# Will this change to a Trainium2 kernel pass its check?

The kernel runs 3 model parts in a row (vith, minicpm2, bitnet) on the 8 cores of one Trainium2 chip. It is written with Tile and Bass and kept as a source tree under src/, which a build step joins into one file. The check builds it, runs it in the instruction-level simulator with the race detector on, and compares the outputs with a reference. The source before the change passes.

## The change

~~~diff
--- a/src/bitnet/plan.py
+++ b/src/bitnet/plan.py
@@ -16,14 +16,14 @@
     Load("b_wu", "bitnet_w_up", "(p k) n -> p k n"),
 ]
 def plan(a):
-    a.buf("b_kn", (P, PAIRS // 4, 4, c.HD), BF16, "v_attn", "v_out")
+    a.buf("b_kn", (P, PAIRS // 4, 4, c.HD), BF16, "v_qkv", "v_out")
     a.buf("b_kT", (P, PAIRS, PAST), BF16, "v_out", "b_attn")
     a.buf("b_vn", (PAST, PAIRS, c.HD), BF16, "m_qkvB", "b_attn")
-    a.buf("b_wqkv", (P, c.TILES, Q_OWN + 2 * KV_OWN), BF16, "m_qkvA", "b_qkv")
+    a.buf("b_wqkv", (P, c.TILES, Q_OWN + 2 * KV_OWN), BF16, "v_ffnA", "b_qkv")
     a.buf("b_wo", (P, c.TILES, Q_OWN), BF16, "m_ffnB", "b_out")
-    a.buf("b_wg", (P, c.TILES, FF_OWN), BF16, "m_ffnB", "b_ffn")
+    a.buf("b_wg", (P, c.TILES, FF_OWN), BF16, "m_ffnA", "b_ffn")
     a.buf("b_wu", (P, c.TILES, FF_OWN), BF16, "b_out", "b_ffn", over="v_hidden")
-    a.buf("b_wd", (c.FF_P, CORES, c.FF_TILES, Q_OWN), BF16, "b_out", "end")
+    a.buf("b_wd", (c.FF_P, CORES, c.FF_TILES, Q_OWN), BF16, "b_attn", "end")
     a.buf("b_rope", (P, P), BF16, "start", "b_attn")
     a.buf("b_gm", (c.T, Q_OWN), BF16, "start", "b_out")
     a.buf("b_rms", (P, c.T), F32, "b_out", "b_ffn")
--- a/src/common/matmul.py
+++ b/src/common/matmul.py
@@ -3,6 +3,12 @@
     for i, (lhsT, rhs) in enumerate(pairs):
         inst = nc.tensor.matmul(out, lhsT=lhsT, rhs=rhs, start=i == 0, stop=i == last)
     return inst
+def accumulate_by(nc, out, pairs, n):
+    last = len(pairs) - 1
+    for i, (lhsT, rhs) in enumerate(pairs):
+        nc.tensor.matmul(out, lhsT=lhsT, rhs=rhs, start=i == 0, stop=i == last)
+        if i % n == n - 1 or i == last:
+            yield
 def keep_warm(k, n):
     out = k.bank("sc", (128, 512)) if n else None
     for _ in range(n):
--- a/src/common/order.py
+++ b/src/common/order.py
@@ -1,4 +1,6 @@
 def gpsimd_behind(k, value):
     touched = k.scratch((1, 1), value.dtype, "touched", 1)
     k.nc.gpsimd.tensor_copy(touched[:], value[:1, :1])
+def sync_behind(k, value):
+    k.nc.sync.keepalive_nop([k.nc.sync.lower_ap(value)])
 
--- a/src/common/stream.py
+++ b/src/common/stream.py
@@ -1,8 +1,9 @@
 from dataclasses import dataclass
 from src.common.dims import P, size
+from src.common.order import sync_behind
 RING = 8
 FULL = (RING, 512 * 1024)
-TRICKLE = 128 * 1024
+WINDOW = (RING, 256 * 1024)
 @dataclass
 class Load:
     buf: str
@@ -15,8 +16,12 @@
         self.k, self.n, self.at = k, 0, 0
         self.depth, self.piece = FULL
         self.sems = [k.tc.alloc_semaphore(f"stream{i}") for i in range(RING)]
-    def trickle(self, depth, pieces=1):
-        self.depth, self.piece, self.at = depth, pieces * TRICKLE, 0
+    def window(self, value, *fills):
+        self.depth, self.piece = WINDOW
+        sync_behind(self.k, value)
+        for fill in fills:
+            fill()
+        yield
     def fill(self, tile, copies):
         sync, self.n = self.k.nc.sync, self.n + 1
         pieces = [p for dst, src in copies for p in split(dst, src, self.piece)]
--- a/src/minicpm2/ffn.py
+++ b/src/minicpm2/ffn.py
@@ -5,20 +5,19 @@
 from src.common.matmul import accumulate
 from src.minicpm2.config import C as c
 def up(k, g):
-    nc, h, hid = k.nc, box(k, f"{g.name}0", CORES, c.TILES, g.mine), k.buf(f"m_hid{g.name}")
+    nc, h, hid, w = k.nc, box(k, f"{g.name}0", CORES, c.TILES, g.mine), k.buf(f"m_hid{g.name}"), k.buf("m_wgu")
     for f in range(c.FF_TILES):
-        acc = k.bank("mm", (c.FF_P, 2, g.tokens))
         cols = slice(f * c.FF_P, (f + 1) * c.FF_P)
-        for i in range(2):
-            w = k.buf("m_wgu")[:, i]
-            accumulate(nc, acc[:, i, :], [(w[:, m, cols], by_owner(h, m)) for m in range(c.TILES)])
-            yield
-        gate, rise = acc[:, 0, :], acc[:, 1, :]
+        gate, rise = (k.bank("mm", (c.FF_P, g.tokens)) for _ in range(2))
+        accumulate(nc, gate, [(w[:, 0, m, cols], by_owner(h, m)) for m in range(c.TILES)])
         t = k.scratch((P, g.tokens), F32, "p", 3)[: c.FF_P, :]
         nc.scalar.activation(t, gate, ACT.Tanh, scale=0.5)
         nc.vector.tensor_scalar(t, t, 0.5, 0.5, ALU.mult, ALU.add)
         nc.vector.tensor_mul(t, t, gate)
+        yield
+        accumulate(nc, rise, [(w[:, 1, m, cols], by_owner(h, m)) for m in range(c.TILES)])
         nc.vector.tensor_mul(hid[:, f, :], t, rise)
+        yield
 def run(k, g):
     yield from up(k, g)
     yield from down.partial(k, c, k.buf(f"m_hid{g.name}"), k.buf("m_wdown"), k.buf("m_wdown"), k.buf("m_part"))
--- a/src/minicpm2/plan.py
+++ b/src/minicpm2/plan.py
@@ -19,9 +19,9 @@
     a.buf("m_cs", (P, 2, 2, c.T), BF16, "start", "m_qkvB")
     a.buf("m_perm", (P, P), BF16, "start", "m_qkvB")
     a.buf("m_sign", (P, 3), F32, "start", "v_attn")
-    a.buf("m_wqkv", (P, c.TILES, Q + 2 * K), BF16, "v_attn", "m_qkvB")
+    a.buf("m_wqkv", (P, c.TILES, Q + 2 * K), BF16, "v_qkv", "m_qkvB")
     for half in range(2):
-        a.buf(f"m_wo{half}", (P, c.TILES // 2, c.D), BF16, "v_attn", "m_ffnA2")
+        a.buf(f"m_wo{half}", (P, c.TILES // 2, c.D), BF16, ("v_qkv", "v_out")[half], "m_ffnA2")
     a.buf("m_wgu", (P, 2, c.TILES, c.FF_TILES * c.FF_P), BF16, "m_qkvA", "b_attn", over="v_hidden")
     a.buf("m_wdown", (c.FF_P, c.FF_TILES, c.D), BF16, "v_ffnA", "b_attn")
     a.buf("m_qA", (P, c.T), BF16, "m_qkvA", "m_qkvB")
--- a/src/minicpm2/qkv.py
+++ b/src/minicpm2/qkv.py
@@ -1,7 +1,7 @@
 from src.common.dims import BF16, CORES, P
 from src.common.exchange import box
 from src.common.groups import in_order
-from src.common.matmul import accumulate
+from src.common.matmul import accumulate, accumulate_by
 from src.minicpm2 import rope
 from src.minicpm2.config import C as c
 from src.minicpm2.config import K, Q
@@ -21,10 +21,9 @@
 def values(k, g):
     nc, w, hg = k.nc, k.buf("m_wqkv"), box(k, f"{g.name}0", CORES, c.TILES, g.mine)
     acc = k.bank("mm", (c.HD, g.tokens))
-    accumulate(nc, acc, [(w[:, m, Q + K :], in_order(hg, m, g)) for m in range(c.TILES)])
+    yield from accumulate_by(nc, acc, [(w[:, m, Q + K :], in_order(hg, m, g)) for m in range(c.TILES)], c.TILES // 2)
     cols = k.scratch((c.HD, g.tokens), BF16, "pT", 2)
     nc.scalar.copy(cols[:], acc)
-    yield
     ps = k.bank("tr", (P, g.chunks, c.HD), BF16)
     for t in range(g.chunks):
         nc.tensor.transpose(ps[:, t, :], cols[:, t * P : (t + 1) * P], k.buf("ident")[: c.HD, : c.HD])
--- a/src/schedule.py
+++ b/src/schedule.py
@@ -44,7 +44,7 @@
     vith_to_minicpm2(k, stream, vith_middle(k, stream))
     minicpm2(k, stream)
     minicpm2_to_bitnet(k, stream)
-    bitnet(k)
+    bitnet(k, stream)
 def vith_start(k, stream):
     pid = k.nc.gpsimd.partition_id()
     v_norm_in.load(k)
@@ -77,45 +77,47 @@
 def vith_middle(k, stream):
     b_cache.load_keys(k, stream)
     stream.issue(m_plan.LOADS)
-    stream.trickle(2)
     m_plan.load_out(k, stream, 0)
     run(v_attention.run(k))
     keys, norms = b_cache.turn_keys(k), v_out_proj.normalize(k, B)
     v_ffn.fold_bias(k)
     run(limit(keys, 3))
-    run(v_out_proj.project(k, A))
+    loads = stream.window(k.buf("v_mixTA")[:, 0, :], lambda: m_plan.load_out(k, stream, 1))
+    run(weave(v_out_proj.project(k, A), (1, loads, 0)))
     run(weave(v_out_proj.normalize(k, A), *spread(v_out_proj.project(k, B), 1)))
     run(weave(limit(norms, 3), *spread(keys, 1, times=3, count=3)))
     run(keys)
     keep_warm(k, 6)
     return norms
 def vith_to_minicpm2(k, stream, norms):
-    stream.trickle(4)
-    m_plan.load_out(k, stream, 1)
-    stream.issue(m_plan.DOWN_LOADS)
-    run(weave(v_ffn.run(k, A), (1, norms, 0)))
+    down = stream.window(k.buf("v_hidA")[:, 0, :], lambda: stream.issue(m_plan.DOWN_LOADS))
+    queries = stream.window(k.buf("v_part")[:, 0, 2, :], lambda: stream.issue(b_plan.LOADS[:1]))
+    run(weave(v_ffn.run(k, A), (1, chain(norms, down), 0), (7, queries, 0)))
     first = chain(call(v_handover.finish, k, A), m_norm_in.run(k, A))
-    run(weave(v_ffn.run(k, B), (5, first, 2), *spread(first, 6)))
-    stream.trickle(5)
-    m_plan.load_hidden(k, stream)
-    stream.issue(b_plan.LOADS[:3])
-    run(v_handover.rows(k, A))
+    keys = stream.window(k.buf("v_hidB")[:, 3, :], lambda: stream.issue(b_plan.LOADS[1:3]))
+    run(weave(v_ffn.run(k, B), (4, keys, 0), (5, first, 2), *spread(first, 6)))
+    run(v_handover.turn_rows(k, A))
     keep_warm(k, 4)
-    run(m_qkv.heads(k, A), call(v_handover.finish, k, B))
+    run(m_qkv.heads(k, A))
+    run(stream.window(k.buf("m_v")[:, 0, :], lambda: m_plan.load_hidden(k, stream)))
+    v_handover.finish(k, B)
+    gpsimd_behind(k, k.buf("m_xB")[:, 0, :])
+    v_handover.send_rows(k, A)
     run(weave(m_attention.run(k, A), *spread(m_norm_in.run(k, B), 1)))
 def minicpm2(k, stream):
-    b_cache.load_values(k, stream)
-    run(v_handover.rows(k, B))
-    heads, norms, ffn = m_qkv.heads(k, B), m_out_proj.normalize(k, A), m_ffn.run(k, A)
-    run(weave(heads, (2, chain(m_out_proj.project(k, A), limit(norms, 1)), 0), (3, norms, 1), (4, norms, 0)))
-    run(weave(m_attention.run(k, B), *spread(ffn, 4)))
-    run(ffn)
+    run(v_handover.turn_rows(k, B))
+    heads, project, norms, ffn = m_qkv.heads(k, B), m_out_proj.project(k, A), m_out_proj.normalize(k, A), m_ffn.run(k, A)
+    values = stream.window(k.buf("m_mixTA")[:, 0, :], lambda: b_cache.load_values(k, stream))
+    behind = call(gpsimd_behind, k, k.buf("m_mixTA")[:, 0, :])
+    rows = chain(behind, call(v_handover.send_rows, k, B))
+    run(weave(heads, (2, chain(limit(project, 1), values, rows, project, limit(norms, 2)), 0), (4, norms, 0)))
+    store = chain(call(gpsimd_behind, k, k.buf("m_hidA")[:, 0, :]), call(v_handover.store, k))
+    gate = stream.window(k.buf("m_hidA")[:, 3, :], lambda: stream.issue(b_plan.LOADS[4:5]))
+    run(weave(m_attention.run(k, B), *spread(chain(limit(ffn, 2), store, ffn), 4)))
+    run(weave(ffn, (4, gate, 0)))
     m_ffn.send(k, A)
     run(m_out_proj.project(k, B))
-    stream.issue(b_plan.LOADS[3:5])
     run(weave(m_out_proj.normalize(k, B), *spread(call(keep_warm, k, 2), 1)))
-    gpsimd_behind(k, k.buf("m_x1B")[:, 0, :])
-    v_handover.store(k)
     keep_warm(k, 4)
     m_handover.finish(k, A)
     run(b_norm_in.run(k))
@@ -123,34 +125,36 @@
     ffn = m_ffn.run(k, B)
     run(m_handover.turn_rows(k, A))
     b_norm_in.send_rows(k)
-    run(limit(ffn, 2))
+    run(limit(ffn, 4))
     b_norm_in.in_order(k)
+    run(stream.window(k.buf("b_hT")[:, 0, :], lambda: stream.issue(b_plan.LOADS[3:4])))
     b_qkv.run(k)
     b_qkv.send(k)
     run(limit(ffn, 4))
     b_attention.turn_heads(k)
+    run(stream.window(k.buf("b_cols")[:, 0, :], lambda: b_plan.load_down(k, stream)))
     gpsimd_behind(k, k.buf("b_cols")[:, 0, :])
     m_handover.send_rows(k, A)
-    run(weave(b_attention.attend(k), *spread(ffn, 1, times=2)))
-    stream.issue(b_plan.LOADS[5:])
-    b_plan.load_down(k, stream)
+    run(b_attention.attend(k))
     b_attention.send(k)
     run(ffn)
+    m_ffn.send(k, B)
+def bitnet(k, stream):
+    b_out_proj.project(k)
+    run(stream.window(k.buf("b_mixT")[:, 0, :], lambda: stream.issue(b_plan.LOADS[5:])))
     m_handover.store(k, A)
-def bitnet(k):
-    b_out_proj.project(k)
     b_out_proj.send(k)
-    m_ffn.send(k, B)
-    keep_warm(k, 8)
+    m_handover.finish(k, B)
+    run(m_handover.turn_rows(k, B))
+    keep_warm(k, 4)
     b_out_proj.turn(k)
     b_out_proj.inverse_rms(k)
+    gpsimd_behind(k, k.buf("b_h2T")[:, 0, :])
+    m_handover.send_rows(k, B)
+    m_handover.store(k, B)
     b_ffn.up(k)
     b_ffn.send(k)
-    m_handover.finish(k, B)
-    run(m_handover.turn_rows(k, B))
-    m_handover.send_rows(k, B)
-    keep_warm(k, 8)
+    keep_warm(k, 16)
     b_ffn.down(k)
-    m_handover.store(k, B)
     b_ffn.output(k, k.outs[2])
 
--- a/src/vith/handover.py
+++ b/src/vith/handover.py
@@ -10,10 +10,10 @@
     add_scaled(k, y[:, :n, :], acc, c.Y_SCALE, x1[:])
     again = y.shape[1] - n
     add_scaled(k, y[:, n:, :], acc[:, :again, :], c.Y_SCALE, x1[:, :again, :])
-def rows(k, g):
-    out = k.buf(f"v_rows{g.name}")
-    yield from transpose.to_rows(k, out, k.buf(f"m_x{g.name}")[:, : c.TILES, :])
-    output.send_rows(k, out[:], g, "y0")
+def turn_rows(k, g):
+    yield from transpose.to_rows(k, k.buf(f"v_rows{g.name}"), k.buf(f"m_x{g.name}")[:, : c.TILES, :])
+def send_rows(k, g):
+    output.send_rows(k, k.buf(f"v_rows{g.name}")[:], g, "y0")
 def store(k):
     for g in GROUPS:
         output.store_rows(k, k.outs[0], g, "y0")
~~~

## Review

The change moves buffer lifetimes, replaces stream.trickle by stream.window and reorders src/schedule.py. Which files make up the source tree under src?

~~~text
$ wc -l src/*
    1 src/NAME
   89 src/bitnet/attention.py
   21 src/bitnet/cache.py
   13 src/bitnet/config.py
   46 src/bitnet/ffn.py
   23 src/bitnet/norm_in.py
   42 src/bitnet/out_proj.py
   51 src/bitnet/plan.py
   23 src/bitnet/qkv.py
   22 src/bitnet/rope.py
  206 src/build.py
   68 src/common/arena.py
   31 src/common/banks.py
   20 src/common/consts.py
   14 src/common/dims.py
   23 src/common/down.py
   54 src/common/exchange.py
   28 src/common/groups.py
   19 src/common/kernel.py
   19 src/common/layer.py
   11 src/common/matmul.py
   51 src/common/norms.py
    3 src/common/order.py
    9 src/common/output.py
   14 src/common/pipeline.py
   21 src/common/residual.py
   26 src/common/root.py
   63 src/common/softmax.py
   51 src/common/stream.py
   20 src/common/transpose.py
   32 src/common/vectors.py
   29 src/common/weave.py
   30 src/main.py
   22 src/minicpm2/attention.py
    4 src/minicpm2/config.py
   26 src/minicpm2/ffn.py
   14 src/minicpm2/handover.py
    8 src/minicpm2/norm_in.py
   11 src/minicpm2/out_proj.py
   50 src/minicpm2/plan.py
   31 src/minicpm2/qkv.py
   40 src/minicpm2/rope.py
  155 src/schedule.py
   23 src/vith/attention.py
    2 src/vith/config.py
   29 src/vith/ffn.py
   19 src/vith/handover.py
   60 src/vith/norm_in.py
   13 src/vith/out_proj.py
   59 src/vith/plan.py
   28 src/vith/qkv.py
 1767 total
~~~

The list shows 51 files, among them src/common/arena.py at 68 lines, src/common/stream.py and src/schedule.py. How does src/common/arena.py turn phase names into addresses, and what does the over argument do?

~~~text
$ cat -n src/common/arena.py | sed -n '1,68p'
1	import random
2	from dataclasses import dataclass
3	from src.common.dims import P, size
4	LIMIT = 189 * 1024
5	GRAIN = 64
6	ORDERS = 600
7	@dataclass
8	class Buffer:
9	    name: str
10	    shape: tuple
11	    dtype: object
12	    first: int
13	    last: int
14	    over: str = ""
15	    offset: int = -1
16	    held: int = -1
17	    @property
18	    def bytes(self):
19	        n = size(self.dtype)
20	        for d in self.shape[1:]:
21	            n *= d
22	        return -(-n // GRAIN) * GRAIN
23	    def meets(self, other):
24	        return self.first <= max(other.last, other.held) and other.first <= max(self.last, self.held)
25	def fit(order):
26	    done, offsets = [], {}
27	    for b in order:
28	        at = 0
29	        for o in sorted((o for o in done if o.meets(b)), key=lambda o: offsets[o.name]):
30	            if offsets[o.name] - at >= b.bytes:
31	                break
32	            at = max(at, offsets[o.name] + o.bytes)
33	        offsets[b.name] = at
34	        done.append(b)
35	    return offsets
36	class Arena:
37	    def __init__(self, stages):
38	        self.at = {s: i for i, s in enumerate(stages)}
39	        self.buffers, self.tiles, self.pool = {}, {}, None
40	    def buf(self, name, shape, dtype, first, last, over=""):
41	        assert name not in self.buffers and shape[0] <= P, name
42	        b = self.buffers[name] = Buffer(name, tuple(shape), dtype, self.at[first], self.at[last], over)
43	        if over:
44	            base = self.buffers[over]
45	            assert max(base.last, base.held) < b.first and b.bytes <= base.bytes, name
46	            base.held = b.last
47	    def solve(self):
48	        rng, best = random.Random(1), None
49	        for n in range(ORDERS):
50	            noise = {b.name: 1 + (0.6 * rng.random() if n else 0) for b in self.buffers.values()}
51	            order = sorted((b for b in self.buffers.values() if not b.over), key=lambda b: (-b.bytes * noise[b.name], b.first, b.name))
52	            offsets = fit(order)
53	            peak = max(offsets[b.name] + b.bytes for b in order)
54	            if best is None or peak < best[0]:
55	                best = (peak, offsets)
56	            if peak <= LIMIT:
57	                break
58	        self.peak = best[0]
59	        assert self.peak <= LIMIT, f"SBUF plan needs {self.peak} bytes"
60	        for b in self.buffers.values():
61	            b.offset = best[1][b.over or b.name]
62	    def open(self, pool):
63	        self.pool = pool
64	    def tile(self, name):
65	        if name not in self.tiles:
66	            b = self.buffers[name]
67	            self.tiles[name] = self.pool.tile(list(b.shape), b.dtype, name=name, tag=name, offset=b.offset)
68	        return self.tiles[name]
~~~

Arena.solve tries up to 600 orders, the first without noise, stops at the first that fits and asserts LIMIT of 189*1024; the over argument shares an offset under the assert at line 45. What do lines 80 to 155 of src/schedule.py order?

~~~text
$ cat -n src/schedule.py | sed -n '80,155p'
80	    stream.trickle(2)
81	    m_plan.load_out(k, stream, 0)
82	    run(v_attention.run(k))
83	    keys, norms = b_cache.turn_keys(k), v_out_proj.normalize(k, B)
84	    v_ffn.fold_bias(k)
85	    run(limit(keys, 3))
86	    run(v_out_proj.project(k, A))
87	    run(weave(v_out_proj.normalize(k, A), *spread(v_out_proj.project(k, B), 1)))
88	    run(weave(limit(norms, 3), *spread(keys, 1, times=3, count=3)))
89	    run(keys)
90	    keep_warm(k, 6)
91	    return norms
92	def vith_to_minicpm2(k, stream, norms):
93	    stream.trickle(4)
94	    m_plan.load_out(k, stream, 1)
95	    stream.issue(m_plan.DOWN_LOADS)
96	    run(weave(v_ffn.run(k, A), (1, norms, 0)))
97	    first = chain(call(v_handover.finish, k, A), m_norm_in.run(k, A))
98	    run(weave(v_ffn.run(k, B), (5, first, 2), *spread(first, 6)))
99	    stream.trickle(5)
100	    m_plan.load_hidden(k, stream)
101	    stream.issue(b_plan.LOADS[:3])
102	    run(v_handover.rows(k, A))
103	    keep_warm(k, 4)
104	    run(m_qkv.heads(k, A), call(v_handover.finish, k, B))
105	    run(weave(m_attention.run(k, A), *spread(m_norm_in.run(k, B), 1)))
106	def minicpm2(k, stream):
107	    b_cache.load_values(k, stream)
108	    run(v_handover.rows(k, B))
109	    heads, norms, ffn = m_qkv.heads(k, B), m_out_proj.normalize(k, A), m_ffn.run(k, A)
110	    run(weave(heads, (2, chain(m_out_proj.project(k, A), limit(norms, 1)), 0), (3, norms, 1), (4, norms, 0)))
111	    run(weave(m_attention.run(k, B), *spread(ffn, 4)))
112	    run(ffn)
113	    m_ffn.send(k, A)
114	    run(m_out_proj.project(k, B))
115	    stream.issue(b_plan.LOADS[3:5])
116	    run(weave(m_out_proj.normalize(k, B), *spread(call(keep_warm, k, 2), 1)))
117	    gpsimd_behind(k, k.buf("m_x1B")[:, 0, :])
118	    v_handover.store(k)
119	    keep_warm(k, 4)
120	    m_handover.finish(k, A)
121	    run(b_norm_in.run(k))
122	def minicpm2_to_bitnet(k, stream):
123	    ffn = m_ffn.run(k, B)
124	    run(m_handover.turn_rows(k, A))
125	    b_norm_in.send_rows(k)
126	    run(limit(ffn, 2))
127	    b_norm_in.in_order(k)
128	    b_qkv.run(k)
129	    b_qkv.send(k)
130	    run(limit(ffn, 4))
131	    b_attention.turn_heads(k)
132	    gpsimd_behind(k, k.buf("b_cols")[:, 0, :])
133	    m_handover.send_rows(k, A)
134	    run(weave(b_attention.attend(k), *spread(ffn, 1, times=2)))
135	    stream.issue(b_plan.LOADS[5:])
136	    b_plan.load_down(k, stream)
137	    b_attention.send(k)
138	    run(ffn)
139	    m_handover.store(k, A)
140	def bitnet(k):
141	    b_out_proj.project(k)
142	    b_out_proj.send(k)
143	    m_ffn.send(k, B)
144	    keep_warm(k, 8)
145	    b_out_proj.turn(k)
146	    b_out_proj.inverse_rms(k)
147	    b_ffn.up(k)
148	    b_ffn.send(k)
149	    m_handover.finish(k, B)
150	    run(m_handover.turn_rows(k, B))
151	    m_handover.send_rows(k, B)
152	    keep_warm(k, 8)
153	    b_ffn.down(k)
154	    m_handover.store(k, B)
155	    b_ffn.output(k, k.outs[2])
~~~

The printed change moves m_wqkv and both halves of m_wo in src/minicpm2/plan.py. Which MiniCPM2 buffers, lifetimes and loads does that file hold?

~~~text
$ cat -n src/minicpm2/plan.py | sed -n '1,50p'
1	from src.common.dims import BF16, CHUNKS, CORES, F32, P
2	from src.common.groups import GROUPS
3	from src.common.stream import Load
4	from src.minicpm2.config import C as c
5	from src.minicpm2.config import K, Q, TURNED
6	ALL = ("core_a", "core_b", "hbm")
7	SHARDS = {f"minicpm2_{n}": (None, ALL) for n in ("w_q", "w_k", "w_v", "w_gate", "w_up")}
8	SHARDS["minicpm2_w_down"] = (ALL, None)
9	VECTORS = [("minicpm2_g_a", c.TILES, P), ("minicpm2_g_m", c.TILES, P)]
10	LOADS = [
11	    Load("m_wqkv", "minicpm2_w_q", cols=(0, Q)),
12	    Load("m_wqkv", "minicpm2_w_k", cols=(Q, Q + K)),
13	    Load("m_wqkv", "minicpm2_w_v", cols=(Q + K, Q + 2 * K)),
14	]
15	DOWN_LOADS = [Load("m_wdown", "minicpm2_w_down", p=c.FF_P)]
16	PHASES = {"A": ("v_ffnB", "m_qkvA", "m_qkvB", "m_ffnA", "m_ffnB"), "B": ("m_qkvA", "m_qkvB", "m_ffnA2", "b_attn", "b_out")}
17	def plan(a):
18	    a.buf("m_cs_rows", (P, 2, CHUNKS, TURNED), BF16, "start", "v_attn")
19	    a.buf("m_cs", (P, 2, 2, c.T), BF16, "start", "m_qkvB")
20	    a.buf("m_perm", (P, P), BF16, "start", "m_qkvB")
21	    a.buf("m_sign", (P, 3), F32, "start", "v_attn")
22	    a.buf("m_wqkv", (P, c.TILES, Q + 2 * K), BF16, "v_attn", "m_qkvB")
23	    for half in range(2):
24	        a.buf(f"m_wo{half}", (P, c.TILES // 2, c.D), BF16, "v_attn", "m_ffnA2")
25	    a.buf("m_wgu", (P, 2, c.TILES, c.FF_TILES * c.FF_P), BF16, "m_qkvA", "b_attn", over="v_hidden")
26	    a.buf("m_wdown", (c.FF_P, c.FF_TILES, c.D), BF16, "v_ffnA", "b_attn")
27	    a.buf("m_qA", (P, c.T), BF16, "m_qkvA", "m_qkvB")
28	    a.buf("m_qB", (c.HD, c.T), BF16, "m_qkvA", "m_qkvB")
29	    a.buf("m_kk", (P, c.T), BF16, "m_qkvA", "m_qkvB")
30	    a.buf("m_v", (P, CHUNKS, c.HD), BF16, "m_qkvA", "m_qkvB")
31	    a.buf("m_part", (P, CORES, c.TILES, GROUPS[0].mine), BF16, "m_ffnA", "b_out")
32	    for g in GROUPS:
33	        n, (arrive, attn, out, ffn, leave) = g.mine, PHASES[g.name]
34	        a.buf(f"m_x{g.name}", (P, c.TILES, n), BF16, arrive, out)
35	        a.buf(f"m_h{g.name}", (P, c.TILES, n), BF16, arrive, attn)
36	        a.buf(f"m_mix{g.name}", (P, g.chunks, c.COLS), BF16, attn, out)
37	        a.buf(f"m_mixT{g.name}", (P, c.TILES, n), BF16, out, out)
38	        a.buf(f"m_x1{g.name}", (P, c.TILES, n), F32, out, leave)
39	        a.buf(f"m_h2{g.name}", (P, c.TILES, n), BF16, out, ffn)
40	        a.buf(f"m_hid{g.name}", (c.FF_P, c.FF_TILES, g.tokens), BF16, {"A": "m_ffnA", "B": "m_ffnB2"}[g.name], ffn)
41	        a.buf(f"m_y{g.name}", (P, c.TILES, n), BF16, leave, "b_ffn")
42	        a.buf(f"m_rows{g.name}", (n, c.D + (1024 if g is GROUPS[0] else 0)), BF16, leave, "b_ffn")
43	def load_out(k, stream, half):
44	    tile, n = k.buf(f"m_wo{half}"), c.TILES // 2
45	    src = k.ins["minicpm2_w_o"].rearrange("(p k) n -> p k n", p=P)[:, half * n : (half + 1) * n, :]
46	    stream.fill(tile, [(tile[:], src)])
47	def load_hidden(k, stream):
48	    tile = k.buf("m_wgu")
49	    copies = [(tile[:, i], k.ins[n].rearrange("(k p) n -> p k n", p=P)) for i, n in enumerate(("minicpm2_w_gate", "minicpm2_w_up"))]
50	    stream.fill(tile, copies)
~~~

The file list gave src/common/weave.py 29 lines. When does weave start a woven entry, and what do its first and last numbers mean?

~~~text
$ cat -n src/common/weave.py | sed -n '1,29p'
1	def run(*stages):
2	    for s in stages:
3	        for _ in s:
4	            pass
5	def chain(*stages):
6	    for s in stages:
7	        yield from s
8	def call(f, *args):
9	    f(*args)
10	    yield
11	def limit(steps, n):
12	    for _ in range(n):
13	        if next(steps, "end") == "end":
14	            return
15	        yield
16	def weave(main, *script):
17	    at = {}
18	    for n, steps, count in script:
19	        at.setdefault(n, []).append((steps, count))
20	    n = 0
21	    for n, _ in enumerate(main, 1):
22	        for steps, count in at.pop(n, ()):
23	            yield from limit(steps, count or 10**6)
24	        yield
25	    for n in sorted(at):
26	        for steps, count in at[n]:
27	            yield from limit(steps, count or 10**6)
28	def spread(steps, first, every=1, times=100, count=1):
29	    return [(first + i * every, steps, count) for i in range(times)]
~~~

The weave runs entry n after main step n, count 0 meaning all. The new up asks for two mm banks of (FF_P, tokens) per feature tile in place of one. How many mm banks rotate, and how is a bank shaped?

~~~text
$ cat -n src/common/banks.py | sed -n '1,31p'
1	from concourse import bass
2	from src.common.dims import BANK_F32, F32, P
3	RINGS = {
4	    "mm": 2,
5	    "sc": 3,
6	    "tr": 1,
7	    "ac": 1,
8	    "st": 1,
9	}
10	assert sum(RINGS.values()) == 8
11	class Banks:
12	    def __init__(self, tc, stack):
13	        self.pools = {
14	            name: stack.enter_context(tc.tile_pool(name=f"psum_{name}", bufs=n, space=bass.MemoryType.PSUM))
15	            for name, n in RINGS.items()
16	        }
17	    def take(self, ring, shape, dtype=F32):
18	        return self.whole(ring, shape, dtype)[1]
19	    def whole(self, ring, shape, dtype=F32):
20	        cols = 1
21	        for d in shape[1:]:
22	            cols *= d
23	        wide = BANK_F32 if dtype == F32 else 2 * BANK_F32
24	        assert cols <= wide, shape
25	        tile = self.pools[ring].tile([P, wide], dtype, name=ring, tag=ring)
26	        v = tile[: shape[0], :cols]
27	        if len(shape) == 3:
28	            v = v.rearrange("p (a b) -> p a b", a=shape[1])
29	        elif len(shape) == 4:
30	            v = v.rearrange("p (a b c) -> p a b c", a=shape[1], b=shape[2])
31	        return tile, v
~~~

The mm ring has 2 banks, and values now yields inside an accumulation. At which steps of heads does that fall in src/minicpm2/qkv.py?

~~~text
$ cat -n src/minicpm2/qkv.py | sed -n '1,31p'
1	from src.common.dims import BF16, CORES, P
2	from src.common.exchange import box
3	from src.common.groups import in_order
4	from src.common.matmul import accumulate
5	from src.minicpm2 import rope
6	from src.minicpm2.config import C as c
7	from src.minicpm2.config import K, Q
8	def heads(k, g):
9	    nc, w, hg, kk = k.nc, k.buf("m_wqkv"), box(k, f"{g.name}0", CORES, c.TILES, g.mine), k.buf("m_kk")
10	    acc = k.bank("mm", (P, 2, g.tokens))
11	    for i in (1, 0):
12	        accumulate(nc, acc[:, i, :], [(w[:, m, i * P : (i + 1) * P], in_order(hg, m, g)) for m in range(c.TILES)])
13	        yield
14	    raw = k.scratch((P, 2, g.tokens), BF16, "pT", 2)
15	    nc.scalar.copy(raw[:], acc)
16	    yield from values(k, g)
17	    lo, hi, every = slice(0, c.HD), slice(c.HD, P), slice(0, P)
18	    outs = [(1, hi, kk[hi, g.cols]), (1, lo, k.buf("m_qB")[:, g.cols]), (0, every, k.buf("m_qA")[:, g.cols])]
19	    yield from rope.turn(k, raw[:], g, outs)
20	    nc.scalar.copy(kk[lo, g.cols], kk[hi, g.cols])
21	def values(k, g):
22	    nc, w, hg = k.nc, k.buf("m_wqkv"), box(k, f"{g.name}0", CORES, c.TILES, g.mine)
23	    acc = k.bank("mm", (c.HD, g.tokens))
24	    accumulate(nc, acc, [(w[:, m, Q + K :], in_order(hg, m, g)) for m in range(c.TILES)])
25	    cols = k.scratch((c.HD, g.tokens), BF16, "pT", 2)
26	    nc.scalar.copy(cols[:], acc)
27	    yield
28	    ps = k.bank("tr", (P, g.chunks, c.HD), BF16)
29	    for t in range(g.chunks):
30	        nc.tensor.transpose(ps[:, t, :], cols[:, t * P : (t + 1) * P], k.buf("ident")[: c.HD, : c.HD])
31	    nc.scalar.copy(k.buf("m_v")[:, g.first : g.first + g.chunks, :], ps)
~~~

m_out_proj.project is woven into heads at step 2, and the file list gave src/common/residual.py 21 lines. How many mm banks does residual.project take between its yields, and when does it first write mixT?

~~~text
$ cat -n src/common/residual.py | sed -n '1,21p'
1	from src.common import transpose
2	from src.common.dims import ALU, P
3	from src.common.matmul import accumulate
4	STEP = 3
5	def project(k, cfg, mix, weights, mixT, x, out):
6	    n_in = mix.shape[1] // P
7	    transpose.to_columns(k, mixT, mix, n_in, strided=True)
8	    yield
9	    w = [b[:, i, :] for b in weights for i in range(n_in // len(weights))]
10	    acc = k.bank("mm", (P, cfg.TILES, mix.shape[0]))
11	    for m in range(cfg.TILES):
12	        cols = slice(m * P, (m + 1) * P)
13	        accumulate(k.nc, acc[:, m, :], [(w[i][:, cols], mixT[:, i, :]) for i in range(n_in)])
14	        if m % STEP == STEP - 1:
15	            yield
16	    add_scaled(k, out, acc, cfg.Y_SCALE, x)
17	def add_scaled(k, out, y, scale, x):
18	    if scale == 1.0:
19	        k.nc.vector.tensor_add(out, y, x)
20	    else:
21	        k.nc.vector.scalar_tensor_tensor(out, y, scale, x, ALU.mult, ALU.add)
~~~

Residual.project writes mixT before its first yield; heads holds at most its own mm bank at steps 2 to 4. The new up also keeps scratch t, tag p with 3 buffers, across a yield. Does src/common/softmax.py take the same tag, and how often per step?

~~~text
$ cat -n src/common/softmax.py | sed -n '1,63p'
1	from dataclasses import dataclass
2	from src.common.dims import ACT, ALU, AX, BF16, F32, P
3	@dataclass
4	class Item:
5	    t: int
6	    h: int
7	    blocks: int
8	    scores: object = None
9	    low: object = None
10	    p: object = None
11	    pT: object = None
12	def maxima(k, it):
13	    it.low = k.scratch((P, 1), F32, "sm_low", 4)
14	    k.nc.vector.tensor_reduce(it.low[:], it.scores, AX.X, ALU.max, negate=True)
15	def exponentials(k, it, total):
16	    it.p = k.scratch((P, 512), BF16, "p", 3)
17	    k.nc.scalar.activation(it.p[:, : it.blocks * P], it.scores, ACT.Exp, bias=it.low[:], accum_out=total)
18	def turn(k, it):
19	    ps = k.bank("tr", (P, it.blocks, P), BF16)
20	    for b in range(it.blocks):
21	        k.nc.tensor.transpose(ps[:, b, :], it.p[:, b * P : (b + 1) * P], k.buf("ident")[:])
22	    it.pT = k.scratch((P, 4, P), BF16, "pT", 2)
23	    k.copy(it.pT[:, : it.blocks, :], ps)
24	def attend(k, cfg, chunks, blocks_of, scores, values, out_of, done):
25	    heads = cfg.HEADS
26	    items = [Item(t, h, blocks_of(t)) for t in chunks for h in range(heads)]
27	    rows = {t: Rows(k, cfg, out_of(t)) for t in chunks}
28	    def at(i):
29	        return items[i] if 0 <= i < len(items) else None
30	    for i in range(-2, len(items) + 2):
31	        if it := at(i + 2):
32	            it.scores = k.bank("sc", (P, it.blocks * P))
33	            scores(it, it.scores)
34	        if it := at(i + 1):
35	            maxima(k, it)
36	        if it := at(i):
37	            exponentials(k, it, rows[it.t].total(it.h))
38	        if it := at(i - 1):
39	            turn(k, it)
40	        if it := at(i - 2):
41	            rows[it.t].mix(it, values)
42	            if it.h == heads - 1:
43	                done(it.t)
44	        if i >= 0:
45	            yield
46	class Rows:
47	    def __init__(self, k, cfg, out):
48	        self.k, self.heads, self.hd, self.out = k, cfg.HEADS, cfg.HD, out
49	        self.totals = self.acc = None
50	    def total(self, h):
51	        if h == 0:
52	            self.totals = self.k.scratch((P, self.heads), F32, "sm_total", 3)
53	        return self.totals[:, h : h + 1]
54	    def mix(self, it, values):
55	        nc = self.k.nc
56	        if it.h == 0:
57	            self.acc = self.k.bank("ac", (P, self.heads, self.hd))
58	        for b in range(it.blocks):
59	            nc.tensor.matmul(self.acc[:, it.h, :], lhsT=it.pT[:, b, :], rhs=values(it, b), start=b == 0, stop=b == it.blocks - 1)
60	        if it.h == self.heads - 1:
61	            inv = self.k.scratch((P, self.heads), F32, "sm_inv", 2)
62	            nc.vector.reciprocal(inv[:], self.totals[:])
63	            nc.vector.tensor_mul(self.out, self.acc, inv[:].unsqueeze(2).broadcast_to([P, self.heads, self.hd]))
~~~

Attention takes tag p once per step, so t, p and p fill 3 buffers at most. The file list gave src/common/down.py 23 lines. At which step does partial write the slice v_part[:, 0, 2, :] that a window names?

~~~text
$ cat -n src/common/down.py | sed -n '1,23p'
1	from src.common.dims import CORES, P
2	from src.common.matmul import accumulate, fold
3	PAIR = 2
4	def partial(k, cfg, hid, w, w_tile, part):
5	    nc, tokens = k.nc, hid.shape[2]
6	    for a in range(0, cfg.TILES, PAIR):
7	        bank, acc = k.banks.whole("mm", (P, PAIR, tokens))
8	        out = part[:, :, a : a + PAIR, :].rearrange("p s m t -> p m s t")
9	        moved = acc.rearrange("p m (s t) -> p m s t", s=CORES)
10	        def fill():
11	            for m in range(PAIR):
12	                cols = slice((a + m) * P, (a + m + 1) * P)
13	                last = accumulate(nc, acc[:, m, :], [(w[: cfg.FF_P, f, cols], hid[: cfg.FF_P, f, :]) for f in range(cfg.FF_TILES)])
14	            return last
15	        def move(on_dve):
16	            return nc.vector.tensor_copy(out, moved) if on_dve else nc.scalar.copy(out, moved)
17	        k.pipeline.step("down", (bank, hid, w_tile, part), fill, move)
18	        yield
19	def folded(k, recv):
20	    tiles, mine = recv.shape[2], recv.shape[3]
21	    acc = k.bank("ac", (P, tiles, mine))
22	    fold(k.nc, acc.rearrange("p m t -> p (m t)"), k.buf("ident")[:], [recv[:, r, :, :].rearrange("p m t -> p (m t)") for r in range(CORES)])
23	    return acc
~~~

Down covers 2 tiles a step through k.pipeline. The file list gave src/vith/ffn.py 29 lines. How many steps does v_ffn.run take before down, which decides what step 7 and step 4 of the windows have written?

~~~text
$ cat -n src/vith/ffn.py | sed -n '1,29p'
1	from src.common import down, vectors
2	from src.common.dims import ACT, BF16, CORES, P
3	from src.common.exchange import box, scatter_tiles
4	from src.common.groups import by_owner
5	from src.common.matmul import accumulate
6	from src.vith import plan
7	from src.vith.config import C as c
8	def fold_bias(k):
9	    nc, w, n = k.nc, plan.w_up(k), c.FF_TILES
10	    b = k.scratch((P, c.TILES), BF16, "v_bm", 1)
11	    nc.vector.tensor_copy(b[:], vectors.cols(k, "vith_b_m"))
12	    acc = k.bank("st", (P, n))
13	    for f in range(n):
14	        accumulate(nc, acc[:, f : f + 1], [(w[:, i, f * P : (f + 1) * P], b[:, i : i + 1]) for i in range(c.TILES)])
15	    nc.vector.tensor_add(k.buf("v_bup")[:], acc, vectors.cols(k, "vith_b_up"))
16	def up(k, g):
17	    nc, h, hid = k.nc, box(k, f"{g.name}0", CORES, c.TILES, g.mine), k.buf(f"v_hid{g.name}")
18	    w_up = plan.w_up(k)
19	    for f in range(c.FF_TILES):
20	        acc = k.bank("mm", (P, g.tokens))
21	        cols = slice(f * P, (f + 1) * P)
22	        accumulate(nc, acc, [(w_up[:, i, cols], by_owner(h, i)) for i in range(c.TILES)])
23	        nc.scalar.activation(hid[:, f, :], acc, ACT.Gelu_apprx_tanh, bias=k.buf("v_bup")[:, f : f + 1])
24	        yield
25	def run(k, g):
26	    part = k.buf("v_part")
27	    yield from up(k, g)
28	    yield from down.partial(k, c, k.buf(f"v_hid{g.name}"), plan.w_down(k), k.buf("v_hidden"), part)
29	    scatter_tiles(k, box(k, f"{g.name}1", CORES, c.TILES, g.mine), part[:])
~~~

Up steps are one per feature tile, then down follows. Which numbers for ViTH and BitNet (D, heads, feature tiles, own columns, cache pairs) decide the plan's sizes and the window steps?

~~~text
$ grep -rnE 'Layer\(|^(CORES|OWN|CHUNKS|WORLD|BANK_F32|PAIRS|PAST|KV|KV_OWN|Q_OWN|FF_OWN|FF_LAST|SEQ|HALF|BATCH|SENDERS|P|A|B|GROUPS)\b.*=|tile_pool\(|arena\.(solve|open)' src
src/main.py:21:    arena.solve()
src/main.py:26:        arena.open(stack.enter_context(tc.tile_pool(name="arena", bufs=1)))
src/main.py:27:        small = stack.enter_context(tc.tile_pool(name="small", bufs=2))
src/minicpm2/config.py:2:C = Layer("minicpm2", T=512, D=1536, HEADS=3, HD=64, FF_P=120, FF_TILES=4, EPS=1e-6, SCALE=0.125, Y_SCALE=0.194)
src/common/groups.py:20:A, B = Group("A", 0, 2), Group("B", 2, 2)
src/common/groups.py:21:GROUPS = (A, B)
src/common/dims.py:2:P = 128
src/common/dims.py:3:CORES = 8
src/common/dims.py:4:WORLD = [list(range(CORES))]
src/common/dims.py:10:CHUNKS = 4
src/common/dims.py:11:OWN = 16
src/common/dims.py:12:BANK_F32 = 512
src/common/banks.py:14:            name: stack.enter_context(tc.tile_pool(name=f"psum_{name}", bufs=n, space=bass.MemoryType.PSUM))
src/vith/config.py:2:C = Layer("vith", T=512, D=1280, HEADS=2, HD=80, FF_P=128, FF_TILES=5, EPS=1e-6, SCALE=0.111803399)
src/bitnet/config.py:3:C = Layer("bitnet", T=96, D=2560, HEADS=20, HD=128, FF_P=128, FF_TILES=4, EPS=1e-6, SCALE=0.088388348)
src/bitnet/config.py:5:KV = 5
src/bitnet/config.py:7:SEQ = C.T // CORES
src/bitnet/config.py:8:PAST = 128
src/bitnet/config.py:9:PAIRS = SEQ * KV
src/bitnet/config.py:10:Q_OWN, KV_OWN = C.D // CORES, KV * C.HD // CORES
src/bitnet/config.py:11:FF_OWN = 3456 // CORES
src/bitnet/config.py:12:FF_LAST = FF_OWN - 3 * C.FF_P
src/bitnet/config.py:13:SENDERS = C.T // 16
src/bitnet/rope.py:4:HALF = c.HD // 2
src/bitnet/attention.py:7:HALF = COLS // 2
~~~

ViTH has 5 feature tiles, so step 7 of v_ffn.run has moved v_part tiles 2 and 3. The offsets of the placement were not computed and semaphore clearing in tile_critical was not read; both stay open. Does the changed kernel pass?

## Verdict

1. The change replaces trickle by window, splits up and values at new yields, and moves row sends, stores and m_ffn.send.
2. Scratch t now crosses a yield. Tag p has 3 buffers (ffn.py 17), softmax.py 16 takes at most one per attention step, and from the fourth on spread gives the chain that holds ffn one step after each, so t survives. Closed.
3. PSUM mm: m_attention takes sc, tr and ac. In heads, project runs at step 2, before values takes its bank; limit(ffn, 4) and limit(ffn, 4) end on even steps of up. Closed.
4. Window values exist: residual.py writes mixT before its first yield; v_part tile 2 is moved at step 7 (five up steps, second pair); v_hidB tile 3 is written at step 4. Closed.
5. b_wu over v_hidden: two limits of 4 exhaust the eight up steps before b_wu is issued. Closed.
6. Open: stream semaphores. b_wg fills before b_wo although it is read later; the old source loaded m_wdown before m_wgu likewise, so a wait cycle is unlikely, but no clearing line was read.
7. Open and heaviest: placement. Arena.solve tries up to 600 orders for a peak within 189*1024. m_hidA starts at m_ffnA but is written while m_attention B still reads m_v, which ends at m_qkvB; offsets were not computed. The old order has the same exposure. A clean run is likely.

Forecast: passes.

## The check

~~~text
tile_stack_vith_minicpm2_bitnet.py: 49 modules, 1626 lines
Relative error of output 0 in the simulator: 3.509e-03
Relative error of output 1 in the simulator: 3.940e-03
Relative error of output 2 in the simulator: 6.534e-03
1 passed
~~~

## What the pass rests on

The changed kernel passed with output errors 3.509e-03, 3.940e-03 and 6.534e-03. The limits of ffn end on even steps of up before BitNet attention takes mm banks. How many mm banks do turn_heads and mix take in src/bitnet/attention.py?

~~~text
$ cat -n src/bitnet/attention.py | sed -n '1,80p'
1	from src.bitnet import qkv
2	from src.bitnet.config import C as c
3	from src.bitnet.config import GROUP, KV, PAIRS, PAST, SEQ
4	from src.common.dims import ACT, ALU, AX, BF16, CORES, F32, P
5	from src.common.exchange import box, gather
6	COLS = c.HEADS * SEQ
7	HALF = COLS // 2
8	def turn_heads(k):
9	    nc, cols, turned = k.nc, k.buf("b_cols"), k.buf("b_turned")
10	    n = c.HEADS + 2 * KV
11	    ps = k.bank("tr", (P, n, SEQ), BF16)
12	    at = 0
13	    for rows, heads in zip(qkv.arrived(k), (c.HEADS, KV, KV)):
14	        for i in range(heads):
15	            nc.tensor.transpose(ps[:, at + i, :], rows[:, i * c.HD : (i + 1) * c.HD], k.buf("ident")[:SEQ, :SEQ])
16	        at += heads
17	    nc.vector.tensor_copy(cols[:], ps)
18	    qk = k.bank("mm", (P, c.HEADS + KV, SEQ))
19	    nc.tensor.matmul(qk, lhsT=k.buf("b_rope")[:], rhs=cols[:, : c.HEADS + KV, :], start=True, stop=True)
20	    nc.vector.tensor_scalar_mul(turned[:, : c.HEADS, :], qk[:, : c.HEADS, :], c.SCALE)
21	    nc.scalar.copy(turned[:, c.HEADS :, :], qk[:, c.HEADS :, :])
22	def grouped(v):
23	    return v.unsqueeze(2).broadcast_to([P, KV, GROUP, SEQ])
24	def by_group(v):
25	    return v.rearrange("p (h g) b -> p h g b", g=GROUP)
26	def pairs():
27	    return [(b * KV + h, slice(h * GROUP, (h + 1) * GROUP), b) for b in range(SEQ) for h in range(KV)]
28	def scores(k):
29	    nc, q, kT = k.nc, k.buf("b_turned")[:, : c.HEADS, :], k.buf("b_kT")
30	    cols = k.bank("sc", (PAST, c.HEADS, SEQ))
31	    for at, heads, b in pairs():
32	        nc.tensor.matmul(cols[:, heads, b], lhsT=kT[:, at, :], rhs=q[:, heads, b], start=True, stop=True)
33	    new = k.scratch((P, c.HEADS, SEQ), F32, "row32", 3)
34	    nc.vector.tensor_mul(by_group(new[:]), by_group(q), grouped(k.buf("b_turned")[:, c.HEADS :, :]))
35	    flat = k.scratch((PAST, c.HEADS, SEQ), F32, "row32", 3)
36	    nc.vector.tensor_copy(flat[:], cols)
37	    rows = k.bank("sc", (HALF, 2, PAST + 1))
38	    flat, new = (t[:].rearrange("p h b -> p (h b)") for t in (flat, new))
39	    halves = [slice(i * HALF, (i + 1) * HALF) for i in range(2)]
40	    for i, here in enumerate(halves):
41	        nc.tensor.matmul(rows[:, i, PAST:], lhsT=new[:, here], rhs=k.buf("ones32")[:, :1], start=True, stop=True)
42	    for i, here in enumerate(halves):
43	        nc.tensor.transpose(rows[:, i, :PAST], flat[:, here], k.buf("ident32")[:])
44	    return rows
45	def softmax(k, rows):
46	    nc = k.nc
47	    low = k.scratch((HALF, 2), F32, "b_low", 1)
48	    nc.vector.tensor_reduce(low[:], rows, AX.X, ALU.max, negate=True)
49	    p = k.scratch((HALF, 2, PAST + 1), BF16, "p", 3)
50	    inv = k.scratch((HALF, 2), F32, "b_total", 1)
51	    for i in range(2):
52	        nc.scalar.activation(p[:, i, :], rows[:, i, :], ACT.Exp, bias=low[:, i : i + 1], accum_out=inv[:, i : i + 1])
53	    nc.vector.reciprocal(inv[:], inv[:])
54	    return p, inv
55	def spread(k, name, column, dtype):
56	    nc = k.nc
57	    ident, ones = (("ident32", "ones32") if dtype == F32 else ("ident", "ones"))
58	    out = k.bank("mm", (P, 2, HALF))
59	    for i in range(2):
60	        diag = k.scratch((HALF, HALF), dtype, name, 2)
61	        nc.scalar.mul(diag[:], k.buf(ident)[:HALF, :HALF], column[:, i : i + 1])
62	        nc.tensor.matmul(out[:, i, :], lhsT=k.buf(ones)[:HALF, :], rhs=diag[:], start=True, stop=True)
63	    return out.rearrange("p a b -> p (a b)").rearrange("p (h b) -> p h b", b=SEQ)
64	def mix(k, p, inv):
65	    nc, v = k.nc, k.buf("b_vn")
66	    turned = k.bank("tr", (PAST, 2, HALF), BF16)
67	    for i in range(2):
68	        nc.tensor.transpose(turned[:, i, :], p[:, i, :PAST], k.buf("ident")[:HALF, :HALF])
69	    pT = k.scratch((PAST, c.HEADS, SEQ), BF16, "pT", 2)
70	    nc.vector.tensor_copy(pT[:].rearrange("p h b -> p (h b)"), turned.rearrange("p a b -> p (a b)"))
71	    acc = k.bank("ac", (c.HD, c.HEADS, SEQ))
72	    for at, heads, b in pairs():
73	        nc.tensor.matmul(acc[:, heads, b], lhsT=v[:, at, :], rhs=pT[:, heads, b], start=True, stop=True)
74	    last = k.scratch((HALF, 2), F32, "b_last", 1)
75	    nc.vector.tensor_copy(last[:], p[:, :, PAST])
76	    new = k.scratch((P, c.HEADS, SEQ), F32, "row32", 3)
77	    nc.vector.tensor_mul(by_group(new[:]), by_group(spread(k, "b_diag", last, BF16)), grouped(k.buf("b_cols")[:, c.HEADS + KV :, :]))
78	    share = spread(k, "b_diag32", inv, F32)
79	    nc.vector.tensor_add(new[:], acc, new[:])
80	    nc.vector.tensor_mul(k.buf("b_mix")[:], new[:], share)
~~~

At which lines does the changed src/schedule.py step ffn of group B?

~~~text
$ grep -rnE 'ffn|turn_heads|b_qkv\.|in_order|attend' src/schedule.py
3:from src.bitnet import ffn as b_ffn
18:from src.minicpm2 import ffn as m_ffn
27:from src.vith import ffn as v_ffn
35:    "start", "v_qkv", "v_attn", "v_out", "v_ffnA", "v_ffnB",
36:    "m_qkvA", "m_qkvB", "m_ffnA", "m_ffnA2", "m_ffnB", "m_ffnB2", "b_qkv", "b_attn", "b_out", "b_ffn", "end",
83:    v_ffn.fold_bias(k)
95:    run(weave(v_ffn.run(k, A), (1, chain(norms, down), 0), (7, queries, 0)))
98:    run(weave(v_ffn.run(k, B), (4, keys, 0), (5, first, 2), *spread(first, 6)))
109:    heads, project, norms, ffn = m_qkv.heads(k, B), m_out_proj.project(k, A), m_out_proj.normalize(k, A), m_ffn.run(k, A)
116:    run(weave(m_attention.run(k, B), *spread(chain(limit(ffn, 2), store, ffn), 4)))
117:    run(weave(ffn, (4, gate, 0)))
118:    m_ffn.send(k, A)
125:    ffn = m_ffn.run(k, B)
128:    run(limit(ffn, 4))
129:    b_norm_in.in_order(k)
131:    b_qkv.run(k)
132:    b_qkv.send(k)
133:    run(limit(ffn, 4))
134:    b_attention.turn_heads(k)
138:    run(b_attention.attend(k))
140:    run(ffn)
141:    m_ffn.send(k, B)
155:    b_ffn.up(k)
156:    b_ffn.send(k)
158:    b_ffn.down(k)
159:    b_ffn.output(k, k.outs[2])
~~~

The reads showed one mm take in turn_heads (line 18) and two spread calls in mix (lines 77 and 78), while schedule lines 128 and 133 advance ffn of group B by 4 and 4 steps. Does an odd step count at line 133 leave a rise bank stranded?

The new up asks for gate and rise together from the mm ring of 2 banks and yields before rise is written. Line 133 of src/schedule.py ends on an even step of up. With 3 steps, rise of feature tile 3 is still unwritten. turn_heads takes an mm bank, then spread in attend wants mm banks, and the matmuls and read of rise come later on the same in-order engines. If the bank of rise is already held there, neither side can go first, so Tile's scheduler should refuse the build with a deadlock on a tile slot.

~~~diff
--- a/src/schedule.py
+++ b/src/schedule.py
@@ -130,7 +130,7 @@
     run(stream.window(k.buf("b_hT")[:, 0, :], lambda: stream.issue(b_plan.LOADS[3:4])))
     b_qkv.run(k)
     b_qkv.send(k)
-    run(limit(ffn, 4))
+    run(limit(ffn, 3))
     b_attention.turn_heads(k)
     run(stream.window(k.buf("b_cols")[:, 0, :], lambda: b_plan.load_down(k, stream)))
     gpsimd_behind(k, k.buf("b_cols")[:, 0, :])
~~~

A deadlock at the build is likely: Tile's scheduler should report a wait for a psum_mm tile slot, held by the rise bank of the up step in src/minicpm2/ffn.py, and no core should run.

~~~text
tile_stack_vith_minicpm2_bitnet.py: 49 modules, 1626 lines
E   concourse.bass_interp.WorkerRaceCondition: Worker process crashed during simulation: 2 (exit code 1), 3 (exit code 1), 4 (exit code 1), 5 (exit code 1), 6 (exit code 1), 7 (exit code 1), 8 (exit code 1)
E   Worker 2 raised bass_rust.RaceCondition: Multi-core race on box_B0_651: prior op issued by core 1, current op issued by core 5 (detected on core 1)
E   WRITE(box_B0_651) without proper synchronization with prior op READ(box_B0_651) which is core 1 PE instruction #3587, but this WRITE is only synchronized with core 1 PE instructions through #3581.
E   Prior Instruction I-4125 :  PE Matmult out=[dt.float32@mm_3597_set:[[512, 120], [1, 256]]] in=[dt.bfloat16@box_B0_651_set+64:[[3072, 128], [384, 8], [1, 32]], dt.bfloat16@m_wgu_1793_set+7080:[[11520, 128], [1, 120]]] start_tensor_calc=False stop_tensor_calc=False tile_size=(128, 128) tile_position=(0, 0) ldweights=False  layer=timed_kernel
E   Current Instruction I-4300 :  PL RemoteDMABroadcastHostgenTriggerAnt wait:S[DVE_88]>=227 out=[dt.bfloat16@box_B0_651_set:[[3072, 96], [1, 2560]]] in=[dt.bfloat16@b_x1h_4254_set:[[320, 96], [1, 320]]] contiguous_bytes=640 remote_sem=143 remote_sem_name=collective_21_88 local_sem_update=SyncUpdate(sync_type='semaphore', id=168, ant_name='DMAHOSTGEN3_88', update_mode='sem-add-imm', update_value=16, update_reg=None) src_stride_d=0 src_stride_i=262144 src_stride_j=0 dst_stride_s=640 dst_stride_i=262144 dst_stride_j=0 dim_i=96 dim_j=1 dst_shared=False cce=0 cce_dtype=0 replica_group_size=8 port_peer_only=False  layer=timed_kernel
E   Prior READ AP: PhysicalAccessPattern(ap=[[3072, 128], [384, 8], [1, 32]], offset=64, dtype=dt.bfloat16, dynamic_ap_info=None, memref='box_B0_651', memsetref='box_B0_651_set', shape_register=None, bass_ap=None)
E   Current WRITE AP: PhysicalAccessPattern(ap=[[3072, 96], [1, 320]], offset=1600, dtype=dt.bfloat16, dynamic_ap_info=None, memref='box_B0_651', memsetref='box_B0_651_set', shape_register=None, bass_ap=None)
E   Shadow view of prior READ:1794
E   Shadow view of current WRITE:2384
E   Prior Instruction Traceback:
E     File "test_sim_stack_vith_minicpm2_bitnet.py", line 1161, in test_tile_stack_vith_minicpm2_bitnet
E       _rtest()
E     File "test_sim_stack_vith_minicpm2_bitnet.py", line 867, in test_tile_stack_vith_minicpm2_bitnet
E       _ret = tile_stack_vith_minicpm2_bitnet_kernel(tc, ins, outs)
E     File "src/main.py:30, in tile_stack_vith_minicpm2_bitnet_kernel
E       schedule__program(common_kernel__Kernel(tc, ins, outs, arena, banks, small), stack)
E     File "src/schedule.py:46, in schedule__program
E       schedule__minicpm2_to_bitnet(k, stream)
E     File "src/schedule.py:140, in schedule__minicpm2_to_bitnet
E       common_weave__run(ffn)
E     File "src/common/weave.py:3, in common_weave__run
E       for _ in s:
E     File "src/minicpm2/ffn.py:22, in minicpm2_ffn__run
E       yield from minicpm2_ffn__up(k, g)
E     File "src/minicpm2/ffn.py:18, in minicpm2_ffn__up
E       common_matmul__accumulate(nc, rise, [(w[:, 1, m, cols], common_groups__by_owner(h, m)) for m in range(minicpm2_config__C.TILES)])
E     File "src/common/matmul.py:4, in common_matmul__accumulate
E       inst = nc.tensor.matmul(out, lhsT=lhsT, rhs=rhs, start=i == 0, stop=i == last)
E   Current Instruction Traceback:
E     File "test_sim_stack_vith_minicpm2_bitnet.py", line 1161, in test_tile_stack_vith_minicpm2_bitnet
E       _rtest()
E     File "test_sim_stack_vith_minicpm2_bitnet.py", line 867, in test_tile_stack_vith_minicpm2_bitnet
E       _ret = tile_stack_vith_minicpm2_bitnet_kernel(tc, ins, outs)
E     File "src/main.py:30, in tile_stack_vith_minicpm2_bitnet_kernel
E       schedule__program(common_kernel__Kernel(tc, ins, outs, arena, banks, small), stack)
E     File "src/schedule.py:47, in schedule__program
E       schedule__bitnet(k, stream)
E     File "src/schedule.py:146, in schedule__bitnet
E       bitnet_out_proj__send(k)
E     File "src/bitnet/out_proj.py:25, in bitnet_out_proj__send
...
E       trigger = self.tc.nc.gpsimd.remote_dma_broadcast_einops(
E     File "concourse/bass.py", line 830, in remote_dma_broadcast_einops
E   (The other workers' errors are in this exception's `raised`, and on stderr.)
1 failed
~~~

## Why

The changed kernel passed with all eight up steps of ffn B, which read box_B0, traced before b_attention.send. Cutting the second limit(ffn, 4) in src/schedule.py to 3 left the last rise matmuls to run(ffn), after that send. Worker 2 raised RaceCondition: core 5's write from b_out_proj.send was synchronized with core 1's PE only through #3581, while the rise matmul reading box_B0 was #3587. The runs do not isolate which arrival carries the missing order.

The try slipped in holding that neither the rise bank nor attend could go first: the build completed and the cores ran, with no deadlock on a psum_mm slot.

In these runs the kernel held with every up read of box_B0 by ffn B traced before b_attention.send, and failed with the last rise reads traced after it.

Read before the verdict: src/common/arena.py:1-68, src/schedule.py:80-155, src/minicpm2/plan.py:1-50, src/common/weave.py:1-29, src/common/banks.py:1-31, src/minicpm2/qkv.py:1-31, src/common/residual.py:1-21, src/common/softmax.py:1-63, src/common/down.py:1-23, src/vith/ffn.py:1-29.
